# Will this change to a Trainium2 kernel pass its check?

The kernel runs 3 model parts in a row (unet, mamba780, pythia1b) on the 8 cores of one Trainium2 chip. It is written with Tile and Bass and kept as a source tree under src/, which a build step joins into one file. The check builds it, runs it in the instruction-level simulator with the race detector on, and compares the outputs with a reference. The source before the change passes.

## The change

~~~diff
--- a/src/common/exchange.py
+++ b/src/common/exchange.py
@@ -49,4 +49,21 @@
             k.pool.wait_ge(k.sem("p2p"), calls * len(engines(r)))
         else:
             k.pool.nop()
+DBG = [("un.q1", 1), ("un.k1", 1), ("un.q2", 1), ("un.k2", 1), ("un.nm", 2), ("un.res", 2), ("un.ln", 2)]
+def probe(k, name):
+    for arm in k.pool.switch_core_id(n=128):
+        r = arm.logical % CORES
+        if r == 0:
+            k.pool.nop()
+            continue
+        peer = get_cc_xor_peer_info(arm.logical, r)
+        mask = 1 << engines(r)[0]
+        k.pool.remote_sem_update(k.sem(DBG[r - 1][0]), k.sem("mn.sqa"), peer.peer_pid, peer.peer_routing_id, mask)
+def probe_wait(k, name):
+    for arm in k.pool.switch_core_id(n=128):
+        if arm.logical % CORES == 0:
+            for r in range(1, CORES):
+                k.pool.wait_ge(k.sem(DBG[r - 1][0]), DBG[r - 1][1] + (1 if name == "D" else 2))
+        else:
+            k.pool.nop()
 
--- a/src/pythia/output.py
+++ b/src/pythia/output.py
@@ -1,4 +1,4 @@
-from src.common.exchange import deal, to_all
+from src.common.exchange import deal, probe, probe_wait, to_all
 from src.common.kernel import ALU, AXIS
 from src.common.stream import RING, TURN, ring
 from src.common.turn import columns, turn
@@ -30,8 +30,11 @@
     s, v, p, dv = k.sb, k.dve, k.pool, k.sem("po.dv")
     v.wait_ge(k.sem("po.pe"), 1)
     v.tensor_copy(s["po"][:].rearrange("p c t -> p (c t)"), bank[:, 0 : TOK * CHUNKS]).then_inc(dv, 1)
+    p.wait_ge(ring(k, L_DN1), TURN * (L_DN1 // RING + 1))
+    probe(k, "D")
     p.wait_ge(dv, 3)
     deal(k, s["rv"][:], s["po"][:].rearrange("p c t -> p (c t)"), "R p (S f) -> S p R f", k.sem("po.r"), k.sem("mg.l"))
+    probe_wait(k, "D")
 def reduce_dve(k):
     s, v, dv = k.sb, k.dve, k.sem("po.dv")
     v.wait_ge(k.sem("po.r"), 16)
~~~

## Review

The diff adds probe and probe_wait to src/common/exchange.py, which signal other cores through semaphores named in DBG and wait on them on the pool engine. What do deal, to_all and their waits do in this file, and how are engines and peers chosen there?

~~~text
$ cat -n src/common/exchange.py | sed -n '1,60p'
1	from concourse.replica_groups import get_cc_xor_peer_info
2	from src.common.kernel import CORES
3	PIECES = 64
4	def to_all(k, dst, src, pattern, arrived, local, **sizes):
5	    return k.pool.remote_dma_broadcast_einops(dst, src, remote_sem=arrived, local_sem=local, repeat=pattern, sizes=sizes or None)
6	def deal(k, dst, src, pattern, arrived, local):
7	    return k.pool.remote_dma_broadcast_einops(dst, src, remote_sem=arrived, local_sem=local, rearrange=pattern)
8	def arrival(k, n, piece):
9	    return k.sem(f"ag{n % 2}{piece}")
10	def gather160(k, n, buf, wide, fold, cut, sem, value):
11	    width = wide.shape[1]
12	    js = width // 128
13	    local = k.sem("agl")
14	    def straight(piece, a, b):
15	        to_all(k, buf[:, 0:8, a:b], wide[:, a:b], "R p t -> S p R t", arrival(k, n, piece), local)
16	    k.pool.wait_ge(sem, value - 1)
17	    straight("A", 0, cut)
18	    k.pool.wait_ge(sem, value)
19	    for h in range(2):
20	        to_all(k, buf[:, 8 + h, 0:width], fold[h : 32 * js : 2, :], "R (j c) t -> S (R c) (j t)", arrival(k, n, "F"), local, j=js)
21	    straight("B", cut, width)
22	def engines(rank):
23	    mask = get_cc_xor_peer_info(rank, rank).peer_dma_mask
24	    return [e for e in range(16) if mask >> e & 1]
25	GAIN = sum(len(engines(r)) for r in range(1, CORES))
26	def to_rank0(k, moves, sem):
27	    for arm in k.pool.switch_core_id(n=128):
28	        r = arm.logical % CORES
29	        if r == 0:
30	            k.pool.nop()
31	            continue
32	        peer = get_cc_xor_peer_info(arm.logical, r)
33	        assert peer.peer_dma_mask == sum(1 << e for e in engines(r))
34	        todo = moves(r)
35	        for i, (dst, src) in enumerate(todo):
36	            mask = sum(1 << e for e in engines(r)[i :: len(todo)])
37	            k.pool.remote_dma(dst, src, k.sem(sem), k.sem("p2p"), peer.peer_pid, peer.peer_routing_id, mask)
38	def on_rank0_wait(k, sem, value, ready):
39	    for arm in k.pool.switch_core_id(n=128):
40	        if arm.logical % CORES == 0:
41	            k.pool.wait_ge(k.sem(sem), value)
42	        else:
43	            k.pool.nop()
44	    k.pool.nop().then_inc(k.sem(ready), 1)
45	def sends_done(k, calls):
46	    for arm in k.pool.switch_core_id(n=128):
47	        r = arm.logical % CORES
48	        if r:
49	            k.pool.wait_ge(k.sem("p2p"), calls * len(engines(r)))
50	        else:
51	            k.pool.nop()
~~~

Exchange.py shows to_all and deal as pool broadcasts with remote and local semaphores, engines(r) from the peer DMA mask, and peers aimed at rank 0 with r as the XOR distance. The probe uses the un.* semaphores of DBG, and names mn.sqa in its call. Where in src/ are these semaphores incremented, waited on or cleared?

~~~text
$ grep -rnE 'un\.(q1|k1|q2|k2|nm|res|ln)|mn\.sqa|"un\.|"mn\.|sem\(f"|f"un|f"mn' src
src/mamba/proj.py:11:    k.pe.wait_ge(k.sem("un.y"), 4)
src/mamba/norm.py:6:SPLIT = (("mn.sqd", range(0, 6)), ("mn.sqa", range(6, 10)))
src/mamba/norm.py:13:        k.dve.tensor_tensor(sq[:, ch], y[:, ch], y[:, ch], ALU.mult).then_inc(k.sem("mn.sqd"), 1)
src/mamba/norm.py:15:        k.act.activation(sq[:, ch], y[:, ch], ACT.Square).then_inc(k.sem("mn.sqa"), 1)
src/mamba/norm.py:17:    s, pe, v, tp, dv = k.sb, k.pe, k.dve, k.sem("mn.pe"), k.sem("mn.dv")
src/mamba/norm.py:27:    by_pool(k, s["rst"][:]).then_inc(k.sem("mn.pool"), 1)
src/mamba/norm.py:29:    s, pe, tp = k.sb, k.pe, k.sem("mn.pe")
src/mamba/norm.py:30:    pe.wait_ge(k.sem("mn.pool"), 1)
src/mamba/norm.py:35:    k.dve.tensor_copy(s["Rb"][:], bank[:, 0:384]).then_inc(k.sem("mn.dv"), 1)
src/mamba/decay.py:9:    v.wait_ge(k.sem("mn.pool"), 1)
src/mamba/rows.py:9:    p.wait_ge(k.sem("un.y"), 4)
src/mamba/rows.py:38:    return k.sem(f"mr.e{WHO[x]}"), WHO[: x + 1].count(WHO[x])
src/mamba/rows.py:56:    deal(k, k.sb["rb"][:, BLOCKS[j]], k.sb["pb"][:, j] if j < 2 else k.sb["pb2"][:], "R (S a) c -> S (R a) c", k.sem(f"mr.r{j}"), k.sem("mr.l"))
src/mamba/rows.py:59:    for wait in ((k.sem(f"mr.r{j}"), 16), *waits):
src/mamba/rows.py:74:        k.act.dma_start(out=dst, in_=src).then_inc(k.sem(f"mo.own{j}"), 16)
src/mamba/gate.py:6:    k.act.wait_ge(k.sem("mn.pool"), 1)
src/mamba/conv.py:11:    v.wait_ge(k.sem("mn.dv"), 2)
src/schedule.py:52:    k.pe.wait_ge(k.sem("un.h"), 8)
src/schedule.py:86:    proj.gate(k, b[6], 2, "mn.dv", 2)
src/schedule.py:185:    on_rank0_wait(k, "un.rows", GAIN, "y0.ok")
src/schedule.py:197:        k.pool.wait_ge(k.sem(f"mo.own{j}"), 48)
src/common/arena.py:33:            fin = k.sem(f"{name}.{e}")
src/common/stream.py:4:    return k.sem(f"w{i % RING}")
src/common/exchange.py:9:    return k.sem(f"ag{n % 2}{piece}")
src/unet/config.py:10:SHARD |= {f"unet_w_{x}": (None, PAIRS) for x in "qkv"} | {f"unet_b_{x}": (PAIRS,) for x in "qkv"}
src/unet/config.py:11:SHARD |= {"unet_w_o": (None, EIGHT)} | {f"unet_{x}": (EIGHT,) for x in VECTORS if x != "time"} | {"unet_time": (None, EIGHT)}
src/unet/output.py:7:    v, s, o, y, g, w, vec = k.dve, k.sb, k.sem("un.o"), k.sem("un.y"), k.sb["gB"], k.sb["wo"], k.sb["vec"]
src/unet/output.py:17:    pe, v, s, o, y = k.pe, k.dve, k.sb, k.sem("un.o"), k.sem("un.y")
src/unet/output.py:27:    k.sp.wait_ge(k.sem("un.y"), 4)
src/unet/output.py:28:    k.sp.dma_start(out=rows_view(dram)[:, :, 0:MINE], in_=k.sb["xt"][:]).then_inc(k.sem("un.own"), 16)
src/unet/output.py:30:    k.pool.wait_ge(k.sem("un.y"), 4)
src/unet/output.py:31:    to_rank0(k, lambda r: [(rows_view(dram)[:, :, MINE * r : MINE * r + MINE], k.sb["xt"][:])], "un.rows")
src/unet/plan.py:63:    return [_rows(k.sb[f"wc{c}"][:, :, j], k.ins[f"unet_w_c{c}"][j]) for j in js]
src/unet/plan.py:65:    dst, src, odd = k.sb[f"w{x}"], k.ins[f"unet_w_{x}"], k.rank(k.sp) % 2
src/unet/conv.py:9:    pe, cv = k.pe, k.sem("un.cv")
src/unet/conv.py:34:    s, a, h = k.sb, k.act, k.sem("un.h")
src/unet/conv.py:42:    gather160(k, n, k.sb[buf], k.sb["h0"][:], k.sb["h1"], CUT, k.sem("un.h"), 2 * n + 2)
src/unet/conv.py:60:    vec, v, cv = k.sb["vec"], k.dve, k.sem("un.cv")
src/unet/conv.py:72:    s, vec, v, cv, dv = k.sb, k.sb["vec"], k.dve, k.sem("un.cv"), k.sem("un.res")
src/unet/conv.py:73:    v.wait_ge(k.sem("un.h"), 2)
(88 lines in all)
~~~

The printed part of the grep shows norm.py lines 6 to 15 incrementing mn.sqa on the activation engine and un.res taken in unet/conv.py; the list was cut, so q1, k1, q2, k2, nm and ln were not shown. The probe passes mn.sqa as a second semaphore. What threshold does the reader in norm.py wait for on mn.sqa?

~~~text
$ cat -n src/mamba/norm.py | sed -n '1,38p'
1	from src.common.exchange import arrival
2	from src.common.kernel import ACT, ALU
3	from src.common.roots import by_pool
4	from src.mamba.config import CH, CHUNKS, EPS
5	GATHER = 4
6	SPLIT = (("mn.sqd", range(0, 6)), ("mn.sqa", range(6, 10)))
7	def squares(k):
8	    y, sq = k.sb["yT"], k.sb["sq"]
9	    for eng in (k.dve, k.act):
10	        for piece, value in (("A", 48), ("F", 96), ("B", 48)):
11	            eng.wait_ge(arrival(k, GATHER, piece), value)
12	    for ch in SPLIT[0][1]:
13	        k.dve.tensor_tensor(sq[:, ch], y[:, ch], y[:, ch], ALU.mult).then_inc(k.sem("mn.sqd"), 1)
14	    for ch in SPLIT[1][1]:
15	        k.act.activation(sq[:, ch], y[:, ch], ACT.Square).then_inc(k.sem("mn.sqa"), 1)
16	def sums(k, bank):
17	    s, pe, v, tp, dv = k.sb, k.pe, k.dve, k.sem("mn.pe"), k.sem("mn.dv")
18	    for name, chunks in SPLIT:
19	        pe.wait_ge(k.sem(name), len(chunks))
20	    for i in range(3):
21	        for ch in range(CHUNKS):
22	            mm = pe.matmul(bank[:, i : i + 1], s["sq"][:, ch, 128 * i : 128 * i + 128], s["wcol"][:, ch : ch + 1], start=(ch == 0), stop=(ch == 9))
23	    mm.then_inc(tp, 1)
24	    v.wait_ge(tp, 1)
25	    v.tensor_scalar(s["rst"][:], bank[:, 0:3], 1.0 / CH, EPS, ALU.mult, ALU.add).then_inc(dv, 1)
26	    k.pool.wait_ge(dv, 1)
27	    by_pool(k, s["rst"][:]).then_inc(k.sem("mn.pool"), 1)
28	def spread(k, bank):
29	    s, pe, tp = k.sb, k.pe, k.sem("mn.pe")
30	    pe.wait_ge(k.sem("mn.pool"), 1)
31	    for i in range(3):
32	        mm = pe.matmul(bank[:, 128 * i : 128 * i + 128], s["rst"][:, i : i + 1].to_broadcast([128, 128]), s["eye"][:])
33	    mm.then_inc(tp, 1)
34	    k.dve.wait_ge(tp, 2)
35	    k.dve.tensor_copy(s["Rb"][:], bank[:, 0:384]).then_inc(k.sem("mn.dv"), 1)
~~~

The cut grep left q1, k1, q2, k2, nm and ln unseen, and the diff adds waits for 2 or 3 on each. Where in src/ are semaphores with these names used, by literal or by a built name?

~~~text
$ grep -rnE '"un\.(q|k|nm|res|ln)|un\.\{|sem\("un\.(q|k)|\.(q1|k1|q2|k2)\b|SPLIT|"mn\.sqa"' src
src/mamba/norm.py:6:SPLIT = (("mn.sqd", range(0, 6)), ("mn.sqa", range(6, 10)))
src/mamba/norm.py:12:    for ch in SPLIT[0][1]:
src/mamba/norm.py:14:    for ch in SPLIT[1][1]:
src/mamba/norm.py:15:        k.act.activation(sq[:, ch], y[:, ch], ACT.Square).then_inc(k.sem("mn.sqa"), 1)
src/mamba/norm.py:18:    for name, chunks in SPLIT:
src/unet/conv.py:72:    s, vec, v, cv, dv = k.sb, k.sb["vec"], k.dve, k.sem("un.cv"), k.sem("un.res")
src/unet/attention.py:12:        pe.wait_ge(k.sem("un.qa"), 1)
src/unet/attention.py:13:        pe.wait_ge(k.sem("un.qd"), 1)
src/unet/attention.py:15:        pe.wait_ge(k.sem("un.qa"), 2)
src/unet/attention.py:16:        pe.wait_ge(k.sem("un.qd"), 2)
src/unet/attention.py:47:        pe.wait_ge(k.sem("un.qa"), 2)
src/unet/attention.py:48:        pe.wait_ge(k.sem("un.qd"), 2)
src/unet/attention.py:50:        pe.wait_ge(k.sem("un.qd"), 3)
src/unet/attention.py:98:    ln = k.sem("un.ln")
src/unet/attention.py:102:    a.activation(s[rec][:], s[rec][:], ACT.Exp, scale=-1.0).then_inc(k.sem("un.nm"), 1)
src/unet/attention.py:103:    v.wait_ge(k.sem("un.nm"), 1 + i)
src/unet/qkv.py:12:        for bank, name, done in ((0, "wq", "un.q1"), (1, "wk", "un.k1"))])
src/unet/qkv.py:20:    mm.then_inc(k.sem("un.q2"), 1)
src/unet/qkv.py:27:    mm.then_inc(k.sem("un.k2"), 1)
src/unet/qkv.py:35:    s, a, v, qa, qd = k.sb, k.act, k.dve, k.sem("un.qa"), k.sem("un.qd")
src/unet/qkv.py:37:    a.wait_ge(k.sem("un.q1"), 1)
src/unet/qkv.py:40:    a.wait_ge(k.sem("un.k2"), 1)
src/unet/qkv.py:42:    v.wait_ge(k.sem("un.k1"), 1)
src/unet/qkv.py:44:    v.wait_ge(k.sem("un.q2"), 1)
src/unet/qkv.py:52:    v.tensor_tensor(s["v0"][:, 3], k.ps[5][:, 0:160], s["bvb"][:], ALU.add).then_inc(k.sem("un.qd"), 1)
~~~

In norm.py pe waits at lines 18-19 for mn.sqa to reach 4, the four squares of chunks 6 to 9. The second grep found q1, k1, q2, k2 in unet/qkv.py, nm and ln in unet/attention.py. The diff puts the probe in pythia/output.py. Where does pythia output stand against the norm, and what follows on pool?

~~~text
$ cat -n src/schedule.py | sed -n '128,207p'
128	    rows.partial_pe(k, 1, b[5], (k.sem("mg.dv"), 2))
129	    p_prep.gains(k)
130	    rows.copy(k, 0, b[7])
131	    rows.copy(k, 1, b[5])
132	    m_output.residual_turn(k, b[0])
133	    gate.turn(k, 1, b[1])
134	    gate.gate(k, 0, b[3])
135	    rows.partial_pe(k, 2, b[4], (k.sem("mo.x"), 3))
136	    gate.turn(k, 0, b[2])
137	    rows.copy(k, 2, b[4])
138	    rows.squares_send(k)
139	    rows.partial_pe(k, 3, b[0], (k.sem("mo.x"), 4))
140	    rows.copy(k, 3, b[0])
141	    load_table(k, SQRT)
142	    rows.partial_pe(k, 4, b[3], (k.sem("mg.out"), 3))
143	    rows.copy(k, 4, b[3])
144	def pythia_layer(k):
145	    b = k.ps
146	    k.sp.wait_ge(k.sem("mo.xp"), 1)
147	    k.sp.wait_ge(k.sem("mo.l"), 64)
148	    stream.issue(k, pythia.L_PO, pythia.out(k) + pythia.down(k, 1))
149	    m_output.sum24(k, b[6])
150	    rows.partial_send(k, 0)
151	    rows.partial_pe(k, 5, b[1], (k.sem("mg.t"), 3))
152	    rows.copy(k, 5, b[1])
153	    rows.partial_send(k, 1)
154	    p_norm.mean(k, b[6][:, 312:336])
155	    rows.partial_pe(k, 6, b[2], (k.sem("mg.t"), 4))
156	    rows.copy(k, 6, b[2])
157	    rows.squares_scale(k)
158	    p_norm.variance(k, b[6][:, 336:360])
159	    load_table(k, EXP)
160	    rows.partial_pe(k, 7, b[7], rows.copied(k, 0))
161	    rows.partial_pe(k, 8, b[5], rows.copied(k, 1))
162	    p_norm.affine(k, 0, "ha")
163	    p_norm.affine(k, 1, "hm")
164	    p_output.begin(k)
165	    k.pe.wait_ge(*rows.copied(k, 2))
166	    for i, out in enumerate((b[4][:, 0:48], b[4][:, 48:96], b[6][:, 0:48])):
167	        p_qkv.project(k, i, out)
168	    rows.copy(k, 7, b[7])
169	    rows.copy(k, 8, b[5])
170	    rows.partial_send(k, 2)
171	    k.pe.wait_ge(*rows.copied(k, 3))
172	    p_qkv.finish(k, b[4][:, 0:96], b[6][:, 0:48], b[0])
173	    k.pe.wait_ge(*rows.copied(k, 5))
174	    p_attention.scores(k, b[3], b[1])
175	    p_attention.softmax(k, b[1])
176	    ffn.up(k, b[0], range(0, 4))
177	    k.pe.wait_ge(k.sem("pq.dv"), 3)
178	    p_attention.turn(k, b[3], b[4])
179	    p_attention.mix(k, b[6])
180	    ffn.up(k, b[0], range(4, 8))
181	    load_table(k, GELU)
182	    ffn.gelu(k, b[0])
183	    p_output.partial(k, b[1])
184	    p_output.send(k, b[1])
185	    on_rank0_wait(k, "un.rows", GAIN, "y0.ok")
186	def last_rows(k, y1):
187	    b = k.ps
188	    rows.finish(k, 0, b[2], rows.copied(k, 8))
189	    rows.send(k, y1[0], 0)
190	    rows.finish(k, 1, b[5])
191	    rows.send(k, y1[1], 1)
192	    rows.finish(k, 2, b[7])
193	    p_output.reduce_dve(k)
194	    rows.send(k, y1[2], 2)
195	    p_output.rows(k, b[0])
196	    for j in range(3):
197	        k.pool.wait_ge(k.sem(f"mo.own{j}"), 48)
198	        on_rank0_wait(k, f"mo.rows{j}", GAIN, f"y1.{j}")
199	    k.pool.wait_ge(k.sem("po.y"), 16)
200	    k.pool.wait_ge(k.sem("agl"), PIECES * 5)
201	    k.pool.wait_ge(k.sem("mg.l"), 16 * 6)
202	    k.pool.wait_ge(k.sem("mr.l"), 16 * 3)
203	    sends_done(k, 4)
204	def store(k, out, dram):
205	    with k.tc.If(k.rank(k.sp) == 0):
206	        k.nc.sync.dma_start(out=out, in_=dram[:, :])
207	def run(k):
~~~

Schedule.py shows p_output.send at line 184 in pythia_layer, long after norm if norm runs in the earlier layer, which these lines do not show; the tail waits at lines 197-203 name mo.own, mo.rows, po.y, agl, mg.l, mr.l and, through sends_done, p2p, not mn.sqa. Where does lib/concourse hold remote_sem_update?

~~~text
$ grep -rnE 'remote_sem_update|def (remote_dma|trigger_dma|wait_ge)\b' lib/concourse
(library or docs, not printed)
~~~

Tile.py lines 1217-1237 and bass.py line 788 hold the data-less update; its increment per engine was not shown. Grep showed un.nm incremented at attention.py line 102 and awaited at 103, with un.ln at 98. How often is each incremented against the base 2 in DBG, and which engines wait?

~~~text
$ cat -n src/unet/attention.py | sed -n '58,125p'
58	        a.wait_ge(k.sem("un.st"), 5)
59	        a.copy(s["mrowc"][:], k.ps[6][:, 0:256]).then_inc(ex, 1)
60	    a.wait_ge(k.sem("un.st"), 2 + rt if rt < 3 else 6)
61	    for i, b in enumerate(TURNED[rt % 2]):
62	        a.activation(s["pt"][:, i, rt], k.ps[b][:], ACT.Exp).then_inc(ex, 1)
63	def shared(k, pair):
64	    pe, a, s, ex = k.pe, k.act, k.sb, k.sem("un.ex")
65	    pe.wait_ge(ex, 8 if pair == 0 else 10)
66	    for rt in range(2):
67	        for half in range(2):
68	            r = slice(256 * pair + 128 * rt, 256 * pair + 128 * rt + 128)
69	            bank, cols = k.ps[TURNED[pair][half]], slice(256 * rt, 256 * rt + 256)
70	            mm = scores_t(k, bank, cols, 64 * half, s["ks"][:, r], s["qs"][:], s["mrowc"][:])
71	    mm.then_inc(k.sem("un.st"), 1)
72	    a.wait_ge(k.sem("un.st"), 7 + pair)
73	    for half in range(2):
74	        src = k.ps[TURNED[pair][half]][:].rearrange("p (r t) -> p r t", r=2)
75	        a.activation(s["ptc"][:, 2 * pair : 2 * pair + 2, 256 * half : 256 * half + 256], src, ACT.Exp).then_inc(ex, 1)
76	def mix_own(k, rt):
77	    k.pe.wait_ge(k.sem("un.ex"), 2 * rt + 3 if rt < 3 else 10)
78	    if rt == 0:
79	        k.pe.wait_ge(k.sem("un.mx"), 12)
80	    for bank in (0, 1):
81	        for head in range(2):
82	            val = k.sb["ones_bf"][:, 0:64] if bank else k.sb["v0"][:, rt, 64 * head : 64 * head + 64]
83	            mm = k.pe.matmul(k.ps[bank][64 * head : 64 * head + 64, :], val, k.sb["pt"][:, head, rt], start=(rt == 0), stop=(rt == 3),
84	                             tile_position=(0, 64 * head))
85	    if rt == 3:
86	        mm.then_inc(k.sem("un.st"), 1)
87	def mix_shared(k):
88	    k.pe.wait_ge(k.sem("un.ex"), 14)
89	    for rt in range(4):
90	        for bank, val in ((6, k.sb["v0"][:, rt, 128:160]), (7, k.sb["ones_bf"][:, 0:32])):
91	            for j in range(4):
92	                mm = k.pe.matmul(k.ps[bank][32 * j : 32 * j + 32, 0:128], val, k.sb["ptc"][:, rt, 128 * j : 128 * j + 128],
93	                                 start=(rt == 0), stop=(rt == 3), tile_position=(0, 32 * j))
94	    mm.then_inc(k.sem("un.st"), 1)
95	def normalize(k, i):
96	    a, v, s = k.act, k.dve, k.sb
97	    rec, mixed, sums, h = (("rec0", k.ps[0][:], k.ps[1][:], "h0"), ("rec1", k.ps[6][:, 0:128], k.ps[7][:, 0:128], "h1"))[i]
98	    ln = k.sem("un.ln")
99	    a.wait_ge(k.sem("un.st"), 9 + i)
100	    a.activation(s[rec][:], sums, ACT.Ln).then_inc(ln, 1)
101	    a.wait_ge(ln, 1 + i)
102	    a.activation(s[rec][:], s[rec][:], ACT.Exp, scale=-1.0).then_inc(k.sem("un.nm"), 1)
103	    v.wait_ge(k.sem("un.nm"), 1 + i)
104	    if i == 0:
105	        v.wait_ge(k.sem("agl"), PIECES * 3)
106	    v.tensor_tensor(s[h][:], mixed, s[rec][:], ALU.mult).then_inc(k.sem("un.h"), 1)
107	def run(k, act_gap):
108	    load_table(k, EXP_LN)
109	    qkv.query_key(k)
110	    qkv.shared_query(k)
111	    qkv.evacuate(k, act_gap)
112	    score(k, 0)
113	    score(k, 1)
114	    qkv.shared_key(k)
115	    score(k, 2)
116	    qkv.value(k, (0, 1))
117	    score(k, 3)
118	    qkv.value(k, (2, 3))
119	    for t in range(4):
120	        maximum(k, t)
121	    qkv.evacuate_value(k)
122	    score(k, 4)
123	    minus_max(k, k.ps[0], ((0, 0, range(4)), (64, 1, range(4))), 8)
124	    k.act.wait_ge(k.sem("un.st"), 1)
125	    k.act.copy(k.sb["mrow"][:], k.ps[0][:]).then_inc(k.sem("un.ex"), 1)
~~~

The diff waits on ring(k, L_DN1) in output.py for TURN times its turn, and schedule.py line 148 issues the pythia.out and pythia.down loads, numbered from L_PO on. What does stream.issue wait on before each load, and how much does one load add to its ring semaphore?

~~~text
$ cat -n src/common/stream.py | sed -n '1,60p'
1	RING = 8
2	TURN = 48
3	def ring(k, i):
4	    return k.sem(f"w{i % RING}")
5	def loaded(k, i):
6	    return ring(k, i), TURN * (i // RING + 1)
7	def issue(k, first, loads):
8	    for i, parts in enumerate(loads, first):
9	        assert len(parts) == 3
10	        if i >= RING:
11	            k.sp.wait_ge(ring(k, i), TURN * (i // RING))
12	        for dst, src in parts:
13	            k.sp.dma_start(out=dst, in_=src).then_inc(ring(k, i), 16)
14	def issue_by(eng, sem, parts):
15	    for dst, src in parts:
16	        eng.dma_start(out=dst, in_=src).then_inc(sem, 16)
~~~

Each normalize call adds 1 to un.ln and un.nm, both awaited at 1+i; TURN is 48, three parts of 16. The increment of un.res and the order with other engines remain open. Another hazard: mn.sqa is named as the local semaphore of the probe's send, and the tail printed has no wait on it. How does the kernel allocate its semaphores, and does it clear them?

~~~text
$ grep -rnE 'def sem\b|alloc_semaphore|sem_clear|clear|barrier|switch_core_id|L_DN1|L_PO|\(dv, [0-9]|v\.wait_ge\(dv|un\.(pair|own)|run\(nc|race' src
src/mamba/norm.py:25:    v.tensor_scalar(s["rst"][:], bank[:, 0:3], 1.0 / CH, EPS, ALU.mult, ALU.add).then_inc(dv, 1)
src/mamba/norm.py:26:    k.pool.wait_ge(dv, 1)
src/mamba/output.py:54:    v.tensor_reduce(s["rs24"][:], s["ssg24"][:], AXIS.X, ALU.add).then_inc(dv, 1)
src/mamba/output.py:55:    v.wait_ge(dv, 1)
src/mamba/output.py:56:    v.tensor_scalar(s["dgs"][:], s["eye"][0:LAST, 0:LAST], s["rs24"][:], None, ALU.mult).then_inc(dv, 1)
src/mamba/output.py:57:    pe.wait_ge(dv, 2)
src/mamba/output.py:60:    v.tensor_scalar(s["rsb"][:], bank_s, 1.0 / INNER, EPS, ALU.mult, ALU.add).then_inc(dv, 1)
src/mamba/output.py:62:    v.wait_ge(dv, 4)
src/mamba/output.py:64:    v.tensor_tensor(s["xf"][:], y, s["rsb"][:].unsqueeze(1).to_broadcast([128, 12, LAST]), ALU.mult).then_inc(dv, 1)
src/mamba/output.py:65:    v.wait_ge(dv, 5)
src/mamba/output.py:67:    v.tensor_tensor(s["xT"][:, 0:12], s["xf"][:], s["xres"][:], ALU.add).then_inc(dv, 1)
src/mamba/decay.py:10:    v.tensor_tensor(blocks(s["dx"][:]), blocks(bank[:, 0:18]), s["rst"][:].unsqueeze(2).to_broadcast([128, 3, 6]), ALU.mult).then_inc(dv, 1)
src/mamba/decay.py:11:    v.wait_ge(dv, 1)
src/mamba/decay.py:12:    v.tensor_tensor(blocks(s["dx"][:]), blocks(s["dx"][:]), s["b18"][:, 0:6].unsqueeze(1).to_broadcast([128, 3, 6]), ALU.add).then_inc(dv, 1)
src/mamba/decay.py:13:    a.wait_ge(dv, 2)
src/mamba/decay.py:20:    v.scalar_tensor_tensor(s["dt"][:], s["dx"][:], 0.0, s["dl"][:], ALU.max, ALU.add).then_inc(dv, 1)
src/mamba/decay.py:21:    v.wait_ge(dv, 3)
src/mamba/decay.py:23:    v.scalar_tensor_tensor(blocks(s["da"][:]), blocks(s["dt"][:]), -1.0, na, ALU.mult, ALU.mult).then_inc(dv, 1)
src/mamba/decay.py:24:    v.wait_ge(dv, 4)
src/mamba/decay.py:25:    v.tensor_copy(s["dah"][:], s["da"][:]).then_inc(dv, 1)
src/mamba/decay.py:26:    v.wait_ge(dv, 5)
src/mamba/decay.py:27:    v.tensor_tensor(s["dal"][:], s["da"][:], s["dah"][:], ALU.subtract).then_inc(dv, 1)
src/mamba/decay.py:30:    pe.wait_ge(dv, 4)
src/mamba/decay.py:34:    v.tensor_scalar(s["nrl"][:], bank[:, 0:18], -1.0, None, ALU.mult).then_inc(dv, 1)
src/mamba/decay.py:35:    v.tensor_copy(s["tot"][:], bank[:, 18:36]).then_inc(dv, 1)
src/mamba/decay.py:36:    v.wait_ge(dv, 8)
src/mamba/decay.py:37:    v.tensor_tensor(s["de"][:], s["tot"][:], s["nrl"][:], ALU.add).then_inc(dv, 1)
src/mamba/decay.py:38:    a.wait_ge(dv, 9)
src/mamba/rows.py:32:    v.tensor_reduce(rs, k.sb["ssr"][:].rearrange("p r i -> p i r"), AXIS.X, ALU.add).then_inc(dv, 1)
src/mamba/rows.py:33:    v.wait_ge(dv, 1)
src/mamba/rows.py:34:    v.tensor_scalar(rs, rs, 1.0 / INNER, EPS, ALU.mult, ALU.add).then_inc(dv, 1)
src/mamba/rows.py:35:    k.pool.wait_ge(dv, 2)
src/mamba/ssd.py:41:        v.tensor_tensor(heads(s["vald"][:, c]), heads(b4[:, 512 * c : 512 * c + 384]), over(s["dt"], c, HEAD), ALU.mult).then_inc(dv, 1)
src/mamba/ssd.py:44:        v.wait_ge(dv, 4 + c)
src/mamba/ssd.py:45:        v.tensor_tensor(heads(s["vald2"][:, c]), heads(s["vald"][:, c]), over(s["de"], c, HEAD), ALU.mult).then_inc(dv, 1)
src/mamba/ssd.py:47:    v.tensor_tensor(heads(s["vald"][:, 2]), heads(b5[:, 0:384]), over(s["dt"], 2, HEAD), ALU.mult).then_inc(dv, 1)
src/mamba/ssd.py:50:    pe.wait_ge(dv, 7)
src/mamba/ssd.py:55:    v.tensor_copy(s["S1"][:], bank1[:, 0:MINE]).then_inc(dv, 1)
src/mamba/ssd.py:56:    v.tensor_tensor(heads(s["Rb"][:]), heads(bank1[:, 0:MINE]), over(s["et"], 1, HEAD), ALU.mult).then_inc(dv, 1)
src/mamba/ssd.py:58:    v.wait_ge(dv, 10)
(154 lines in all)
~~~

The cut list did not show the allocation or clearing of semaphores. The tail hazard on mn.sqa stays open, and the library decides it. What do the docs say about a local semaphore of a remote send still in flight at kernel end, and about the amount by which a sem-only update increments?

~~~text
$ grep -rnE 'remote_sem_update|local_sem|in flight|outstanding|end of the kernel|kernel end|kernel'"'"'s end|left over' docs
(library or docs, not printed)
~~~

The amount of the sem-only update was not shown. How does the kernel object allocate and release semaphores such as mn.sqa, after a tail that does not wait for it?

~~~text
$ cat -n src/common/kernel.py | sed -n '1,75p'
1	from concourse import mybir
2	BF, F32 = mybir.dt.bfloat16, mybir.dt.float32
3	ACT = mybir.ActivationFunctionType
4	ALU = mybir.AluOpType
5	AXIS = mybir.AxisListType
6	P = 128
7	CORES = 8
8	class Placed(dict):
9	    touched = frozenset()
10	    def __getitem__(self, name):
11	        self.touched = self.touched | {name}
12	        return super().__getitem__(name)
13	class Kernel:
14	    def __init__(self, tc, ins, outs):
15	        nc = tc.nc
16	        self.tc, self.nc = tc, nc
17	        self.ins, self.outs = {n: x[:] for n, x in ins.items()}, [x[:] for x in outs]
18	        self.pe, self.act, self.dve, self.pool, self.sp = nc.tensor, nc.scalar, nc.vector, nc.gpsimd, nc.sync
19	        self.sb, self.ps, self.sems, self._rank = Placed(), Placed(), {}, {}
20	    def sem(self, name):
21	        if name not in self.sems:
22	            self.sems[name] = self.tc.alloc_semaphore(name.replace(".", "_"))
23	        return self.sems[name]
24	    def rank(self, eng):
25	        if id(eng) not in self._rank:
26	            self._rank[id(eng)] = eng.partition_id()
27	        return self._rank[id(eng)]
~~~

Kernel.py line 22 takes each name from tc.alloc_semaphore and has no clear, so release is Tile's affair. The tail at schedule.py 196-203 waits for p2p but not mn.sqa. Does tile.py require the caller to await a send's local semaphore before its release at the end, or does ring order on the later p2p sends cover it?

~~~text
$ grep -rnE 'local_sem.*(end|wait|clear|free|complet|before|race)|(end|wait|clear|free|before|race).*local_sem|def alloc_semaphore|clear_and_free|in ring order|FIFO|ring order' lib/concourse/tile.py
(library or docs, not printed)
~~~

The grep did not show whether ring order also covers the local completion at release. That stays open, as do the total of un.res, the update's increment and the later users of the L_DN1 ring. Does the changed kernel pass the check?

## Verdict

1. The change makes cores with r above 0 send a data-less update to core 0 before deal, with local completion on mn.sqa; core 0 waits for all seven after deal.
2. Core 0's counts: normalize (attention.py 100-103) adds 1 per call to un.ln and un.nm, and the waits stand at 1+i, which fits base 2. For un.q1, un.k1, un.q2 and un.k2, the grep shows their names at qkv.py 12-27 and waits at 1 at 37-44. The total of un.res was not read: open, likely 2. That peers probe after these waits is likely through the gathers, not read.
3. mn.sqa: norm.py 15 gives four increments and line 19 awaits 4 on pe. Pool then waits at line 26 for the DVE result that follows those matmuls, so if the norm precedes the probe, as is likely, the late increment cannot meet that wait.
4. Deadlock: each peer sends before its own deal wait, and core 0 waits only after its deal. A cycle is unlikely; the L_DN1 ring (stream.py 5-13) has its later users unread.
5. The tail: schedule.py 199-203 awaits po.y, agl, mg.l, mr.l and, through exchange.py 45-51, p2p at its old count. None of the lines read there awaits mn.sqa after the probe. Its local increment is then likely unordered with the release of semaphores at the end. Later p2p sends may order it by ring; that is open. This risk weighs most, and is taken to fire.

Forecast: semaphore race.

## The check

~~~text
tile_stack_unet_mamba780_pythia1b.py: 39 modules, 1878 lines
E   concourse.bass_interp.WorkerRaceCondition: Worker process crashed during simulation: 2 (exit code 1), 3 (exit code 1), 4 (exit code 1), 5 (exit code 1), 6 (exit code 1), 7 (exit code 1), 8 (exit code 1)
E   Worker 2 raised bass_rust.SemaphoreRace: Pool (I-7157) clears semaphore 167:mn_sqa from 5 to 0 but is not ordered after these increments of it, which may then land after it:
E     Pool (I-3325) (incremented it to 5)
E   (The other workers' errors are in this exception's `raised`, and on stderr.)
1 failed
~~~

## Finding the cause

On worker 2 the clear of mn_sqa from 5 to 0 is not ordered after the increment to 5 from the pool's send, so ring order does not cover it. Is sends_done called once, is mn.sqa incremented elsewhere, and is the probe called more than once?

~~~text
$ grep -rnE 'sends_done|probe|mn\.sqa|squares\(k\)' src
src/mamba/norm.py:6:SPLIT = (("mn.sqd", range(0, 6)), ("mn.sqa", range(6, 10)))
src/mamba/norm.py:7:def squares(k):
src/mamba/norm.py:15:        k.act.activation(sq[:, ch], y[:, ch], ACT.Square).then_inc(k.sem("mn.sqa"), 1)
src/pythia/output.py:1:from src.common.exchange import deal, probe, probe_wait, to_all
src/pythia/output.py:34:    probe(k, "D")
src/pythia/output.py:37:    probe_wait(k, "D")
src/schedule.py:3:from src.common.exchange import GAIN, PIECES, arrival, on_rank0_wait, sends_done
src/schedule.py:67:    norm.squares(k)
src/schedule.py:203:    sends_done(k, 4)
src/common/exchange.py:45:def sends_done(k, calls):
src/common/exchange.py:53:def probe(k, name):
src/common/exchange.py:61:        k.pool.remote_sem_update(k.sem(DBG[r - 1][0]), k.sem("mn.sqa"), peer.peer_pid, peer.peer_routing_id, mask)
src/common/exchange.py:62:def probe_wait(k, name):
~~~

The grep shows sends_done called once, at schedule.py line 203, the probe called once, at output.py line 34, and norm.py line 15 as the other increment of mn.sqa. The squares run from schedule.py line 67. Does a wait for 5 in the peers' arm of sends_done order the increment before the clear?

SemaphoreRace on worker 2: Pool's clear of mn_sqa from 5 to 0 (I-7157) is not ordered after Pool's increment to 5 (I-3325). The squares at norm.py line 15 raise mn.sqa to 4, one for each of chunks 6 to 9, and pe awaits that 4 at line 19. The change's probe (exchange.py line 61, called from output.py line 34) names mn.sqa as the local semaphore of its send on every core with r above 0, so its completion adds the fifth. The waits at schedule.py 197-202 and p2p in sends_done do not cover it, and nothing else waits for 5. The completion may therefore land after the release at the end of the kernel. Workers 2 to 8 crashed, which are the cores that send the probe.

~~~diff
--- a/src/common/exchange.py
+++ b/src/common/exchange.py
@@ -47,6 +47,7 @@
         r = arm.logical % CORES
         if r:
             k.pool.wait_ge(k.sem("p2p"), calls * len(engines(r)))
+            k.pool.wait_ge(k.sem("mn.sqa"), 5)
         else:
             k.pool.nop()
 DBG = [("un.q1", 1), ("un.k1", 1), ("un.q2", 1), ("un.k2", 1), ("un.nm", 2), ("un.res", 2), ("un.ln", 2)]
~~~

The check likely passes: the peers' pool waits for 5, four squares plus one probe completion, before the clear, and the wait for 4 on pe stays long past. The probe and its place are kept. What remains uncertain is the total of un.res on core 0, whose lines were not read; a wrong base there would show as a deadlock or race.

~~~text
tile_stack_unet_mamba780_pythia1b.py: 39 modules, 1879 lines
Relative error of output 0 in the simulator: 2.766e-03
Relative error of output 1 in the simulator: 4.697e-03
Relative error of output 2 in the simulator: 5.477e-03
1 passed
~~~

## Why

On cores with r above 0, probe in src/common/exchange.py names mn.sqa as the local semaphore of its remote_sem_update. The four squares at src/mamba/norm.py line 15 raise mn.sqa to 4, and the send's completion raises it to 5. Neither the wait for 4 at norm.py line 19 nor the waits at src/schedule.py lines 197 to 203 covered that fifth increment. The first run ended in SemaphoreRace on worker 2: Pool's clear of mn_sqa from 5 to 0 was not ordered after Pool's increment to 5. With one added pool wait for 5 on mn.sqa, in those cores' arm of sends_done, the check passed. In these runs, the clear of mn.sqa raced when no wait counted the probe send's local completion on it, and held when the sending cores' pool waited for the full count.

Read before the verdict: src/common/exchange.py:1-60, src/mamba/norm.py:1-38, src/schedule.py:128-207, src/unet/attention.py:58-125, src/common/stream.py:1-60, src/common/kernel.py:1-75.
